# Will this change to a Trainium2 kernel pass its check?

The kernel runs 3 model parts in a row (eva02, sana, gemma270) on the 8 cores of one Trainium2 chip. It is written with Tile and Bass and kept as a source tree under src/, which a build step joins into one file. The check builds it, runs it in the instruction-level simulator with the race detector on, and compares the outputs with a reference. The source before the change passes.

## The change

~~~diff
--- a/src/eva02/attend.py
+++ b/src/eva02/attend.py
@@ -1,5 +1,5 @@
 from concourse import mybir
-from src.eva02 import peaks, qkv, rope
+from src.eva02 import norm_in, peaks, qkv, rope
 OP = mybir.AluOpType
 ACT = mybir.ActivationFunctionType
 SUMS = 7
@@ -57,29 +57,36 @@
     copy = m.nc.scalar.copy if lane is m.act else m.nc.vector.tensor_copy
     L.mixT_at.append(lane.mark(copy(L.mixT[:, tiles[0] * 128 : tiles[-1] * 128 + 128], ps)))
     m.bank_free(L.mixT_at[-1], bank)
-def run(m, L):
-    peaks.whole(m, L, 0, (0, 2))
-    peaks.half(m, L, 1, 0, (4, 5))
-    for tile in range(4):
-        qkv.project_v(m, L, tile)
+def run(m, L, biases):
+    peaks.half(m, L, 0, 0, (0, 1))
+    qkv.project_v(m, L, 0)
+    peaks.half(m, L, 0, 1, (4, 5))
+    peaks.join(m, L, 0)
+    norm_in.weight_parts(m, L, "v", biases, 3)
+    qkv.project_v(m, L, 1)
+    peaks.half(m, L, 1, 0, (0, 1))
+    norm_in.turn_weight_parts(m, L, "v", 6, m.act)
+    qkv.project_v(m, L, 2, 3)
+    peaks.half(m, L, 1, 1, (4, 5))
+    peaks.move(m, L, 0, 6, True, m.act)
+    qkv.correct_v(m, L, 0)
+    scores(m, L, 0)
     qkv.keep_v(m, L, 0, m.act)
+    rope.products(m, L, "q", 0, 1, 256, 512)
     qkv.project(m, L, "q", 4, 5)
-    peaks.half(m, L, 1, 1, (0, 1))
+    peaks.join(m, L, 1)
+    rope.combine(m, L, "q", 0, 4, m.act, 256, 512)
     qkv.project(m, L, "q", 6, 7)
     qkv.correct(m, L, "q", 1)
     rope.products_beside(m, L, "q", 1, 0)
-    peaks.move(m, L, 0, 4, True, m.act)
-    scores(m, L, 0)
-    peaks.join(m, L, 1)
     peaks.half(m, L, 2, 0, (5, 4))
-    for tile in (4, 5):
-        qkv.project_v(m, L, tile)
+    qkv.project_v(m, L, 4, 5)
     scores(m, L, 1)
     values(m, L, 0)
     peaks.move(m, L, 1, SUMS, False, m.act)
     peaks.half(m, L, 2, 1)
-    for tile in (6, 7):
-        qkv.project_v(m, L, tile)
+    qkv.project_v(m, L, 6, 7)
+    qkv.correct_v(m, L, 1)
     qkv.keep_v(m, L, 1, m.dve)
     scores(m, L, 2)
     values(m, L, 1)
--- a/src/eva02/layer.py
+++ b/src/eva02/layer.py
@@ -18,59 +18,60 @@
         setattr(L, name, {})
     L.bank_turn = -1
     L.p_at, L.p_free = [None] * 3, [None] * 3
-def projections(m, L, cols, strided):
+def projections(m, L, biases, strided):
     act, dve, pool = m.act, m.dve, m.pool
     warm.keep(m, 7, 6, m.const["hot_at"])
     norm_in.stats(m, L, 0, 1)
-    norm_in.scale(m, L, "k", dve, strided)
+    norm_in.scale(m, L, "k", dve, strided, range(4))
+    norm_in.scale(m, L, "k", pool, strided, range(4, 8))
     for tile, count in enumerate((8, 1, 2)):
         norm_in.turn(m, L, tile, act)
+        if tile == 1:
+            biases.turn(6)
         warm.keep(m, 7, count)
     norm_in.stats(m, L, 2, 3)
+    norm_in.turn(m, L, 3, act)
     qkv.project(m, L, "k", 0, 1)
     norm_in.scale(m, L, "q", pool, strided)
-    norm_in.turn(m, L, 3, act)
+    norm_in.turn(m, L, 4, act)
     qkv.project(m, L, "k", 2)
     norm_in.join(m, L, 0)
     norm_in.stats(m, L, 4)
-    norm_in.turn(m, L, 4, act)
+    norm_in.turn(m, L, 5, act)
     qkv.project(m, L, "k", 3)
     norm_in.token_parts(m, L, 0)
-    rope.over_std(m, L, 0, dve)
-    norm_in.stats(m, L, 5, 6, 7)
-    norm_in.turn_token_parts(m, L, 0, 6, act)
-    norm_in.turn(m, L, 5, act)
+    rope.over_std(m, L, 0, pool)
+    norm_in.turn(m, L, 6, act)
+    qkv.project(m, L, "k", 4)
+    norm_in.turn(m, L, 7, act)
+    norm_in.stats(m, L, 5)
+    norm_in.turn_token_parts(m, L, 0, 7, act)
+    qkv.project(m, L, "k", 5)
+    norm_in.weight_sums(m, L, "qk", strided, 6)
+    norm_in.weight_parts(m, L, "qk", biases, 6)
+    qkv.project(m, L, "k", 6)
+    norm_in.turn_weight_parts(m, L, "qk", 2, act)
+    norm_in.stats(m, L, 6, 7)
+    norm_in.scale(m, L, "v", pool, strided)
     rope.tables(m, L, 0, (6, 7), (act, act))
-    qkv.project(m, L, "k", 4)
-    norm_in.turn(m, L, 6, act)
-    qkv.project(m, L, "k", 5)
-    norm_in.turn(m, L, 7, act)
+    qkv.correct(m, L, "k", 0)
+    qkv.project(m, L, "q", 0, 1, 2, 3)
+    qkv.correct(m, L, "q", 0)
+    qkv.project(m, L, "k", 7)
     norm_in.join(m, L, 1)
-    norm_in.scale(m, L, "v", pool, strided)
-    norm_in.weight_sums(m, L, "qk", strided, 7)
-    cols.turn(6)
-    qkv.project(m, L, "k", 6)
+    rope.products(m, L, "q", 0, 1, 0, 256)
     norm_in.token_parts(m, L, 1)
     rope.over_std(m, L, 1, dve)
-    qkv.project(m, L, "k", 7)
     norm_in.turn_token_parts(m, L, 1, 6, act)
-    norm_in.weight_parts(m, L, "qk", cols, 7)
-    qkv.project(m, L, "q", 0, 1)
-    norm_in.turn_weight_parts(m, L, "qk", 1, act)
-    qkv.correct(m, L, "k", 0)
+    qkv.correct(m, L, "k", 1)
+    rope.combine(m, L, "q", 0, 7, act, 0, 256)
+    rope.tables(m, L, 1, (0, 1), (act, act))
     rope.products(m, L, "k", 0, 0)
-    rope.tables(m, L, 1, (2, 0), (act, act))
-    qkv.project(m, L, "q", 2, 3)
-    qkv.correct(m, L, "q", 0)
-    qkv.correct(m, L, "k", 1)
-    rope.products(m, L, "q", 0, 1)
-    norm_in.weight_sums(m, L, "v", strided, 7)
     rope.combine(m, L, "k", 0, 3, act)
-    rope.products(m, L, "k", 1, 2)
-    norm_in.weight_parts(m, L, "v", cols, 7)
-    rope.combine(m, L, "q", 0, 5, act)
-    rope.combine(m, L, "k", 1, 4, act)
-    norm_in.turn_weight_parts(m, L, "v", 7, act)
+    for a, bank in ((0, 6), (256, 4)):
+        rope.products(m, L, "k", 1, 2, a, a + 256)
+        rope.combine(m, L, "k", 1, bank, act, a, a + 256)
+    norm_in.weight_sums(m, L, "v", strided, 3)
     m.preload("Exp")
 def rest(m, L, cols, rows, with_piece, beside_norm, at_end):
     clear_old(m, L)
--- a/src/eva02/peaks.py
+++ b/src/eva02/peaks.py
@@ -15,15 +15,6 @@
         q, k = (L.arm[n][rows(h), :] for n in "qk")
         inst = m.nc.tensor.matmul(m.psum.bank(bank), q[:, tile * 128 : (tile + 1) * 128], k[:, half * 512 : half * 512 + 512], start=True, stop=True)
     L.scored[tile, half] = m.pe.mark(inst)
-def whole(m, L, tile, pairs):
-    for half in range(2):
-        score(m, L, tile, half, [pair + half for pair in pairs])
-    m.dve.wait(L.filled)
-    for h, pair in enumerate(pairs):
-        m.dve.wait(L.scored[tile, 1])
-        src = m.psum.banks(pair, 2).rearrange("p a b -> p (a b)")
-        L.rounded[tile] = m.dve.mark(m.nc.vector.tensor_reduce(L.spread[:, tile, 64 * h : 64 * h + 1], src, X, OP.max))
-        m.bank_free(L.rounded[tile], pair, pair + 1)
 def half(m, L, tile, half, banks=None):
     banks = banks or [next_bank(L), next_bank(L)]
     score(m, L, tile, half, banks)
--- a/src/eva02/qkv.py
+++ b/src/eva02/qkv.py
@@ -2,7 +2,7 @@
 from src.eva02 import norm_in
 OP = mybir.AluOpType
 ACT = mybir.ActivationFunctionType
-BANKS = {("k", 0): 3, ("k", 1): 4, ("q", 0): 5, ("q", 1): 6}
+BANKS = {("k", 0): 3, ("k", 1): 4, ("q", 0): 5, ("q", 1): 2}
 def project(m, L, n, *tiles):
     for tile in tiles:
         g, i = divmod(tile, 4)
@@ -16,15 +16,21 @@
     m.pe.wait(L.ax_at[g], L.aw_at[n])
     at, i = slice(g * 512, (g + 1) * 512), norm_in.NAMES.index(n)
     L.raw_at[n, g] = m.pe.mark(m.nc.tensor.matmul(m.psum.bank(BANKS[n, g]), L.aw[:, i, :], L.ax[:, at], start=False, stop=True, skip_group_check=True))
-def project_v(m, L, tile):
-    bank, at = 7 - tile // 4, slice(tile * 128, (tile + 1) * 128)
-    if tile % 4 == 0:
-        m.bank_wait(bank)
-    m.pe.wait(L.xT_at[tile], L.wg_at["v"], L.ax_at[tile // 4], L.aw_at["v"])
-    out = m.psum.bank(bank)[:, (tile % 4) * 128 : (tile % 4 + 1) * 128]
-    for k in range(8):
-        m.nc.tensor.matmul(out, L.xT[:, k, at], L.wg["v"][:, k, :], start=k == 0, stop=False)
-    L.v_done = m.pe.mark(m.nc.tensor.matmul(out, L.ax[:, at], L.aw[:, 2, :], start=False, stop=True))
+def project_v(m, L, *tiles):
+    for tile in tiles:
+        bank, at = 7 - tile // 4, slice(tile * 128, (tile + 1) * 128)
+        if tile % 4 == 0:
+            m.bank_wait(bank)
+        m.pe.wait(L.xT_at[tile], L.wg_at["v"])
+        out = m.psum.bank(bank)[:, (tile % 4) * 128 : (tile % 4 + 1) * 128]
+        for k in range(8):
+            m.nc.tensor.matmul(out, L.xT[:, k, at], L.wg["v"][:, k, :], start=tile % 4 + k == 0, stop=False, skip_group_check=True)
+def correct_v(m, L, g):
+    m.pe.wait(L.ax_at[g], L.aw_at["v"])
+    for tile in range(4 * g, 4 * g + 4):
+        out = m.psum.bank(7 - g)[:, (tile % 4) * 128 : (tile % 4 + 1) * 128]
+        inst = m.nc.tensor.matmul(out, L.ax[:, tile * 128 : (tile + 1) * 128], L.aw[:, 2, :], start=False, stop=True, skip_group_check=True)
+    L.v_done = m.pe.mark(inst)
 def keep_v(m, L, g, lane):
     lane.wait(L.v_done, L.va_ones, L.rstd_at[g])
     bank, tiles = 7 - g, range(4 * g, 4 * g + 4)
--- a/src/eva02/rope.py
+++ b/src/eva02/rope.py
@@ -21,13 +21,14 @@
         lane.wait(m.pe.mark(inst))
         L.tables_at[g].append(lane.mark(copy(L.trigT[:, i, g * 512 : (g + 1) * 512], m.psum.bank(bank))))
         m.bank_free(L.tables_at[g][-1], bank)
-def products(m, L, n, g, slot):
+def products(m, L, n, g, slot, a=0, b=512):
     v, dve = m.nc.vector, m.dve
-    dve.wait(L.raw_at[n, g], L.tables_at[g], L.turn_free.get(slot))
-    x = m.psum.bank(BANKS[n, g]).unsqueeze(1).to_broadcast([128, 2, 512])
-    done = dve.mark(v.tensor_tensor(L.t[:, slot, :, :], x, L.trigT[:, :, g * 512 : (g + 1) * 512], OP.mult))
+    dve.wait(L.raw_at[n, g], L.tables_at[g], L.turn_free.get(slot) if a == 0 else None)
+    x = m.psum.bank(BANKS[n, g])[:, a:b].unsqueeze(1).to_broadcast([128, 2, b - a])
+    done = dve.mark(v.tensor_tensor(L.t[:, slot, :, a:b], x, L.trigT[:, :, g * 512 + a : g * 512 + b], OP.mult))
     L.products_at[n, g] = (slot, done)
-    m.bank_free(done, BANKS[n, g])
+    if b == 512:
+        m.bank_free(done, BANKS[n, g])
 def products_beside(m, L, n, g, slot):
     at, g_ = slice(g * 512, (g + 1) * 512), m.nc.gpsimd
     m.act.wait(L.raw_at[n, g])
@@ -38,15 +39,15 @@
     for i in range(2):
         done = m.pool.mark(g_.tensor_tensor(L.t[:, slot, i, :], x, L.trigT[:, i, at], OP.mult))
     L.products_at[n, g] = (slot, done)
-def combine(m, L, n, g, bank, lane):
-    at, t = slice(g * 512, (g + 1) * 512), m.nc.tensor
+def combine(m, L, n, g, bank, lane, a=0, b=512):
+    t, out = m.nc.tensor, m.psum.bank(bank)[:, 0 : b - a]
     slot, done = L.products_at[n, g]
     m.pe.wait(done, m.const["eye_at"])
     m.bank_wait(bank)
-    t.matmul(m.psum.bank(bank), m.const["eye"], L.t[:, slot, 0, :], start=True, stop=False)
-    summed = L.turn_free[slot] = m.pe.mark(t.matmul(m.psum.bank(bank), m.const["swap"], L.t[:, slot, 1, :], start=False, stop=True))
+    t.matmul(out, m.const["eye"], L.t[:, slot, 0, a:b], start=True, stop=False)
+    summed = L.turn_free[slot] = m.pe.mark(t.matmul(out, m.const["swap"], L.t[:, slot, 1, a:b], start=False, stop=True))
     lane.wait(summed)
     copy = m.nc.scalar.copy if lane is m.act else m.nc.vector.tensor_copy
-    L.arm_at[n, g] = lane.mark(copy(L.arm[n][:, at], m.psum.bank(bank)))
+    L.arm_at[n, g] = lane.mark(copy(L.arm[n][:, g * 512 + a : g * 512 + b], out))
     m.bank_free(L.arm_at[n, g], bank)
 
--- a/src/schedule.py
+++ b/src/schedule.py
@@ -10,7 +10,8 @@
 from src.gemma270.plan import Plan as GemmaPlan, cols as gemma_cols, load_cache, loads as gemma_loads
 from src.sana import layer as sana, norm_in, qkv as sana_qkv
 from src.sana.plan import Plan as SanaPlan, loads as sana_loads
-EVA_COLS = [("eva02_g_m", 8), ("eva02_b_m", 8), ("eva02_g_hid", 11), ("eva02_b_hid", 11), ("eva02_b_q", 1), ("eva02_b_k", 1), ("eva02_b_v", 1)]
+EVA_COLS = [("eva02_g_m", 8), ("eva02_b_m", 8), ("eva02_g_hid", 11), ("eva02_b_hid", 11)]
+BIASES = [("eva02_b_q", 1), ("eva02_b_k", 1), ("eva02_b_v", 1)]
 SANA_COLS = [("sana_g_a", 9), ("sana_b_a", 9), ("sana_g_m", 9), ("sana_b_m", 9), ("sana_b_q", 9), ("sana_b_mup", 12)]
 ROWS = [("eva02_b_gate", 0, 0), ("sana_b_o", 0, 1344), ("eva02_b_up", 32, 0), ("sana_b_mdown", 32, 1344)]
 ROWS += [("sana_b_k", 64, 0), ("sana_b_v", 64, 1152), ("eva02_b_o", 96, 0), ("eva02_b_down", 96, 1024)]
@@ -32,6 +33,7 @@
     G = GemmaPlan(m, S.y)
     shelf = Shelf(m.sbuf, "c", "const")
     consts.place(m, shelf)
+    biases = consts.Columns(m, shelf, "b", BIASES)
     cols = consts.Columns(m, shelf, "e", EVA_COLS)
     scols = consts.Columns(m, shelf, "s", SANA_COLS)
     gcols = consts.Columns(m, shelf, "g", gemma_cols())
@@ -43,6 +45,8 @@
     with m.section("eva02_sana"):
         consts.load(m, m.act)
         tokens.load_all(m, E, lambda: strided.load(m.sp))
+        biases.clear()
+        biases.load(m.act)
         consts.build(m)
         for x in (cols, scols, gcols):
             x.clear()
@@ -50,9 +54,9 @@
         eva02.begin(m, E)
         eva02.fill(m, E)
         rows.clear()
-        eva02.projections(m, E, cols, strided)
+        eva02.projections(m, E, biases, strided)
         hello = m.exchange.hello(E.arm_at["k", 1])
-        attend.run(m, E)
+        attend.run(m, E, biases)
         m.preload("Sqrt")
         small = [lambda: rows.load(m.sp, ROWS), lambda: scols.load(m.sp), lambda: gcols.load(m.sp), lambda: tokens.load_own(m, E)]
         for load, upto in zip(small, ("e_gate0", "e_up0", "e_gate1", "e_up1")):
@@ -63,6 +67,7 @@
         load_cache(m, G, "v", [], [0])
         m.sp.wait(hello)
         project.trade(m, E, rows, lambda: turn_keys((0, 1), (3, 6), m.dve, m.act)())
+        cols.turn(7)
         scols.turn(4)
         gcols.turn(5)
         m.sp.wait(m.exchange.sent["mix"])
~~~

## Review

The change moves bias columns, splits rope products and regroups PSUM accumulation in eva02. Which files does src/ hold, and where are they?

~~~text
$ wc -l src/*
     1 src/NAME
   206 src/build.py
    57 src/common/arena.py
   107 src/common/consts.py
    27 src/common/dense.py
    73 src/common/exchange.py
    77 src/common/machine.py
    33 src/common/norm.py
     3 src/common/order.py
    25 src/common/pair.py
    59 src/common/stream.py
    42 src/common/turn.py
     6 src/common/warm.py
   110 src/eva02/attend.py
    13 src/eva02/config.py
    62 src/eva02/ffn.py
    26 src/eva02/hidden.py
   108 src/eva02/layer.py
    96 src/eva02/norm_in.py
    47 src/eva02/peaks.py
    65 src/eva02/plan.py
    35 src/eva02/project.py
    40 src/eva02/qkv.py
    51 src/eva02/rope.py
    35 src/eva02/tokens.py
    77 src/gemma270/attend.py
    17 src/gemma270/cache.py
     8 src/gemma270/config.py
    77 src/gemma270/ffn.py
    27 src/gemma270/layer.py
    47 src/gemma270/plan.py
    28 src/gemma270/project.py
    76 src/gemma270/qkv.py
    22 src/gemma270/rms.py
    15 src/gemma270/tables.py
    12 src/main.py
    14 src/sana/config.py
    38 src/sana/ffn.py
    44 src/sana/layer.py
    37 src/sana/mix.py
    16 src/sana/norm_in.py
    46 src/sana/plan.py
    40 src/sana/project.py
    63 src/sana/qkv.py
   102 src/schedule.py
  2210 total
~~~

The list shows src/common/consts.py at 107 lines, which the change uses through Columns for the new biases object. How do Columns.clear and load use memory and queues?

~~~text
$ cat -n src/common/consts.py | sed -n '1,80p'
1	import numpy as np
2	from concourse import mybir
3	from src.common.arena import BF16, FP32, Shelf
4	from src.common.machine import Batch
5	OP = mybir.AluOpType
6	def swap_matrix():
7	    p = np.zeros((128, 128), np.float32)
8	    for i in range(0, 128, 2):
9	        p[i + 1, i] = -1.0
10	        p[i, i + 1] = 1.0
11	    return p
12	def place(m, shelf):
13	    c = m.const
14	    c["raw"] = shelf.put("raw", [128, 256], FP32)
15	    c["eye32"] = c["raw"][:, 0:128]
16	    c["pair"] = shelf.put("pair", [128, 256], BF16)
17	    c["eye"], c["swap"] = c["pair"][:, 0:128], c["pair"][:, 128:256]
18	    for name, n, dtype in (("ones", 128, BF16), ("zero", 8, FP32), ("eps", 1, FP32), ("eps_sana", 1, FP32)):
19	        c[name] = shelf.put(name, [128, n], dtype)
20	    c["hot"] = shelf.put("hot", [128, 4, 128], BF16)
21	    c["spare_row"] = c["hot"].rearrange("p a b -> p (a b)")
22	def load(m, lane):
23	    table = m.nc.inline_tensor(np.concatenate([np.eye(128, dtype=np.float32), swap_matrix()], axis=1), name="eye_swap")
24	    batch = Batch(m.tc, "eye_load")
25	    batch.add(lane, m.const["raw"], table[:, :])
26	    m.preload("Sqrt")
27	    m.const["eye32_at"] = batch.all
28	def build(m):
29	    nc, c = m.nc, m.const
30	    for name, value in (("ones", 1.0), ("zero", 0.0), ("eps", 1e-6), ("eps_sana", 1e-5)):
31	        c["ones_at"] = m.pool.mark(nc.gpsimd.memset(c[name], value))
32	    hot = c["hot"]
33	    m.dve.wait(m.dve.mark(nc.vector.memset(hot, 0.0)))
34	    for i in range(4):
35	        c["hot_at"] = m.dve.mark(nc.vector.memset(hot[32 * i : 32 * i + 1, i, :], 1.0))
36	    m.act.wait(c["eye32_at"])
37	    c["eye_at"] = m.act.mark(nc.scalar.copy(c["pair"], c["raw"]))
38	class Rows:
39	    def __init__(self, m, shelf, width):
40	        self.m = m
41	        self.t = shelf.put("rows", [128, width], BF16)
42	        self.at = {}
43	    def clear(self):
44	        self.zeroed = self.m.pool.mark(self.m.nc.gpsimd.memset(self.t, 0.0))
45	    def load(self, lane, names):
46	        batch = Batch(self.m.tc, "rows")
47	        lane.wait(self.zeroed)
48	        for name, part, col in names:
49	            source = self.m.ins[name]
50	            n = source.shape[0]
51	            batch.add(lane, self.t[part : part + 1, col : col + n], source[:].unsqueeze(0))
52	            self.at[name] = (part, col)
53	        self.loaded = batch.all
54	    def row(self, name, a, b):
55	        part, col = self.at[name]
56	        self.m.pe.wait(self.loaded, self.m.const["hot_at"])
57	        return self.m.const["hot"][:, part // 32, :], self.t[:, col + a : col + b]
58	class Columns:
59	    def __init__(self, m, shelf, group, names):
60	        self.m, self.at, self.group = m, {}, group
61	        total = 0
62	        for name, n in names:
63	            self.at[name] = (total, n)
64	            total += n
65	        self.total = total
66	        self.raw = shelf.put(f"stage_{group}", [128, 128], BF16)
67	        self.t = shelf.put(f"cols_{group}", [128, total], FP32)
68	    def clear(self):
69	        self.zeroed = self.m.pool.mark(self.m.nc.gpsimd.memset(self.raw, 0.0))
70	    def load(self, lane):
71	        batch = Batch(self.m.tc, f"cols_{self.group}")
72	        lane.wait(self.zeroed)
73	        for name, (at, n) in self.at.items():
74	            source = self.m.ins[name]
75	            if len(source.shape) == 2:
76	                source = source[0, :]
77	            whole = source.shape[0] // 128
78	            batch.add(lane, self.raw[at : at + whole, :], source[0 : whole * 128].rearrange("(n p) -> n p", p=128))
79	            if whole < n:
80	                batch.add(lane, self.raw[at + whole : at + n, :], source[-128 + source.shape[0] :].unsqueeze(0))
~~~

consts.py lines 58-80 show that Columns makes a 128 by 128 BF16 stage and zeroes it on Pool before loading, and lines 23-27 show one load batch. What does Columns.turn wait on, how does it use its bank, and on which engine does it copy?

~~~text
$ cat -n src/common/consts.py | sed -n '80,107p'
80	                batch.add(lane, self.raw[at + whole : at + n, :], source[-128 + source.shape[0] :].unsqueeze(0))
81	        self.loaded = batch.all
82	    def turn(self, bank):
83	        m = self.m
84	        m.pe.wait(self.loaded, m.const["eye_at"])
85	        m.bank_wait(bank)
86	        out = m.psum.half_words(bank, self.total)
87	        done = m.pe.mark(m.nc.tensor.transpose(out, self.raw[0 : self.total, :], m.const["eye"][0 : self.total, 0 : self.total]))
88	        m.act.wait(done)
89	        self.ready = m.act.mark(m.nc.scalar.copy(self.t, out))
90	        m.bank_free(self.ready, bank)
91	    def col(self, name, i):
92	        at, n = self.at[name]
93	        assert i < n
94	        return self.t[:, at + i : at + i + 1]
95	class Strided:
96	    def __init__(self, m, shelf, gain, shift):
97	        self.m, self.names = m, (gain, shift)
98	        self.raw = shelf.put("strided_raw", [128, 2, 8], BF16)
99	    def load(self, lane):
100	        batch = Batch(self.m.tc, "strided")
101	        for i, name in enumerate(self.names):
102	            batch.add(lane, self.raw[:, i, :], self.m.ins[name].rearrange("(p k) -> p k", k=8))
103	        self.loaded = batch.all
104	    def gain(self, k):
105	        return self.raw[:, 0, k : k + 1]
106	    def shift(self, k):
107	        return self.raw[:, 1, k : k + 1]
~~~

The change adds correct_v and a start flag raised once for four tiles in qkv.py, with the group check skipped. How do the present project, correct and project_v raise start and stop, and which waits stand there?

~~~text
$ cat -n src/eva02/qkv.py | sed -n '1,40p'
1	from concourse import mybir
2	from src.eva02 import norm_in
3	OP = mybir.AluOpType
4	ACT = mybir.ActivationFunctionType
5	BANKS = {("k", 0): 3, ("k", 1): 4, ("q", 0): 5, ("q", 1): 6}
6	def project(m, L, n, *tiles):
7	    for tile in tiles:
8	        g, i = divmod(tile, 4)
9	        if i == 0:
10	            m.bank_wait(BANKS[n, g])
11	        m.pe.wait(L.xT_at[tile], L.wg_at[n])
12	        out = m.psum.bank(BANKS[n, g])[:, i * 128 : (i + 1) * 128]
13	        for k in range(8):
14	            m.nc.tensor.matmul(out, L.wg[n][:, k, :], L.xT[:, k, tile * 128 : (tile + 1) * 128], start=i + k == 0, stop=False, skip_group_check=True)
15	def correct(m, L, n, g):
16	    m.pe.wait(L.ax_at[g], L.aw_at[n])
17	    at, i = slice(g * 512, (g + 1) * 512), norm_in.NAMES.index(n)
18	    L.raw_at[n, g] = m.pe.mark(m.nc.tensor.matmul(m.psum.bank(BANKS[n, g]), L.aw[:, i, :], L.ax[:, at], start=False, stop=True, skip_group_check=True))
19	def project_v(m, L, tile):
20	    bank, at = 7 - tile // 4, slice(tile * 128, (tile + 1) * 128)
21	    if tile % 4 == 0:
22	        m.bank_wait(bank)
23	    m.pe.wait(L.xT_at[tile], L.wg_at["v"], L.ax_at[tile // 4], L.aw_at["v"])
24	    out = m.psum.bank(bank)[:, (tile % 4) * 128 : (tile % 4 + 1) * 128]
25	    for k in range(8):
26	        m.nc.tensor.matmul(out, L.xT[:, k, at], L.wg["v"][:, k, :], start=k == 0, stop=False)
27	    L.v_done = m.pe.mark(m.nc.tensor.matmul(out, L.ax[:, at], L.aw[:, 2, :], start=False, stop=True))
28	def keep_v(m, L, g, lane):
29	    lane.wait(L.v_done, L.va_ones, L.rstd_at[g])
30	    bank, tiles = 7 - g, range(4 * g, 4 * g + 4)
31	    src = m.psum.bank(bank).rearrange("p (t h e) -> p t h e", t=4, h=2)
32	    if lane is m.act:
33	        for tile in tiles:
34	            out = L.va[:, tile, :, 0:64]
35	            L.va_at[g] = m.act.mark(m.nc.scalar.activation(out, src[:, tile % 4, :, :], ACT.Identity, bias=m.const["zero"][:, 0:1], scale=L.rstd[:, tile : tile + 1]))
36	    else:
37	        over = L.rstd[:, tiles[0] : tiles[-1] + 1].unsqueeze(2).to_broadcast([128, 4, 64])
38	        for h in range(2):
39	            L.va_at[g] = lane.mark(lane.e.tensor_tensor(L.va[:, tiles[0] : tiles[-1] + 1, h, 0:64], src[:, :, h, :], over, OP.mult))
40	    m.bank_free(L.va_at[g], bank)
~~~

The change adds banks and engine orders, so wait, mark, bank_wait and bank_free decide the hazards. How does src/common/machine.py keep the waits and the bank owners?

~~~text
$ cat -n src/common/machine.py | sed -n '1,77p'
1	from contextlib import contextmanager
2	from concourse import mybir
3	from src.common import arena
4	class Lane:
5	    def __init__(self, tc, engine, name):
6	        self.e = engine
7	        self.sem = tc.alloc_semaphore(f"{name}_count")
8	        self.n, self.seen, self.section = 0, {}, None
9	    def enter(self, section):
10	        self.n, self.section = 0, section
11	        self.seen = {k: v for k, v in self.seen.items() if k[1] is None}
12	    def mark(self, inst):
13	        inst.then_inc(self.sem, 1)
14	        self.n += 1
15	        return (self.sem, self.n, self.section)
16	    @property
17	    def so_far(self):
18	        return (self.sem, self.n, self.section)
19	    def wait(self, *marks):
20	        for m in marks:
21	            if isinstance(m, list):
22	                self.wait(*m)
23	            elif m is not None and m[2] in (None, self.section):
24	                sem, value, section = m
25	                key = (id(sem), section)
26	                if self.seen.get(key, 0) < value:
27	                    self.e.wait_ge(sem, value)
28	                    self.seen[key] = value
29	class Batch:
30	    def __init__(self, tc, name):
31	        self.sem = tc.alloc_semaphore(name)
32	        self.n = 0
33	    def add(self, lane, out, in_):
34	        lane.e.dma_start(out=out, in_=in_).then_inc(self.sem, 16)
35	        self.n += 16
36	    @property
37	    def all(self):
38	        return (self.sem, self.n, None)
39	class Machine:
40	    def __init__(self, tc, ins):
41	        nc = tc.nc
42	        self.tc, self.nc, self.ins = tc, nc, ins
43	        self.pe = Lane(tc, nc.tensor, "pe")
44	        self.act = Lane(tc, nc.scalar, "act")
45	        self.dve = Lane(tc, nc.vector, "dve")
46	        self.pool = Lane(tc, nc.gpsimd, "pool")
47	        self.sp = Lane(tc, nc.sync, "sp")
48	        self.lanes = (self.pe, self.act, self.dve, self.pool, self.sp)
49	        self.sbuf = arena.Sbuf(nc)
50	        self.psum = arena.Psum(nc)
51	        self.const = {}
52	        self.stream = None
53	        self.exchange = None
54	    @contextmanager
55	    def section(self, name):
56	        done = {}
57	        for lane in self.lanes:
58	            lane.enter(name)
59	        self.psum.free = [None] * 8
60	        before = {i.name for i in self.nc.all_instructions()}
61	        with self.tc.tile_critical(name=name, done=done):
62	            self.also, self.named = {}, []
63	            yield self
64	            body = [i for i in self.nc.all_instructions() if i.name not in before]
65	            mine = [*self.sbuf.touched(body), self.psum.t[:], *self.named]
66	            for lane in self.lanes[:4]:
67	                if lane.n:
68	                    done[(lane.sem, lane.n)] = mine
69	            for (sem, value, _), tensors in self.also.items():
70	                done[(sem, value)] = tensors
71	    def preload(self, function):
72	        self.nc.scalar.preload_act_table(getattr(mybir.ActivationFunctionType, function))
73	    def bank_wait(self, bank):
74	        self.pe.wait(self.psum.free[bank])
75	    def bank_free(self, mark, *banks):
76	        for b in banks:
77	            self.psum.free[b] = mark
~~~

The change splits products and combine by columns in rope.py and drops the turn_free wait for a above 0. How do over_std and tables feed them, and what does turn_free guard?

~~~text
$ cat -n src/eva02/rope.py | sed -n '1,51p'
1	from concourse import mybir
2	from src.eva02.qkv import BANKS
3	OP = mybir.AluOpType
4	def over_std(m, L, g, lane):
5	    at = slice(g * 4, g * 4 + 4)
6	    lane.wait(L.trig_at, L.rstd_at[g])
7	    over = L.rstd[:, at].unsqueeze(2).unsqueeze(3).to_broadcast([128, 4, 32, 2])
8	    for i in range(2):
9	        dst = L.wide[:, at, i, :].rearrange("p t (d r) -> p t d r", r=2)
10	        L.wide_at[g] = lane.mark(lane.e.tensor_tensor(dst, L.trig[:, i, at, :].unsqueeze(3).to_broadcast([128, 4, 32, 2]), over, OP.mult))
11	def tables(m, L, g, banks, lanes):
12	    m.pe.wait(L.wide_at[g], m.const["eye_at"])
13	    L.tables_at[g] = []
14	    for i, (bank, lane) in enumerate(zip(banks, lanes)):
15	        copy = m.nc.scalar.copy if lane is m.act else m.nc.vector.tensor_copy
16	        m.bank_wait(bank)
17	        for t in range(4):
18	            for h in range(2):
19	                out = m.psum.bank(bank)[64 * h : 64 * h + 64, t * 128 : (t + 1) * 128]
20	                inst = m.nc.tensor.matmul(out, L.wide[:, 4 * g + t, i, :], m.const["eye"], start=True, stop=True)
21	        lane.wait(m.pe.mark(inst))
22	        L.tables_at[g].append(lane.mark(copy(L.trigT[:, i, g * 512 : (g + 1) * 512], m.psum.bank(bank))))
23	        m.bank_free(L.tables_at[g][-1], bank)
24	def products(m, L, n, g, slot):
25	    v, dve = m.nc.vector, m.dve
26	    dve.wait(L.raw_at[n, g], L.tables_at[g], L.turn_free.get(slot))
27	    x = m.psum.bank(BANKS[n, g]).unsqueeze(1).to_broadcast([128, 2, 512])
28	    done = dve.mark(v.tensor_tensor(L.t[:, slot, :, :], x, L.trigT[:, :, g * 512 : (g + 1) * 512], OP.mult))
29	    L.products_at[n, g] = (slot, done)
30	    m.bank_free(done, BANKS[n, g])
31	def products_beside(m, L, n, g, slot):
32	    at, g_ = slice(g * 512, (g + 1) * 512), m.nc.gpsimd
33	    m.act.wait(L.raw_at[n, g])
34	    x = L.x[:, 0, 0:512]
35	    copied = m.act.mark(m.nc.scalar.copy(x, m.psum.bank(BANKS[n, g])))
36	    m.bank_free(copied, BANKS[n, g])
37	    m.pool.wait(copied, L.tables_at[g], L.turn_free.get(slot))
38	    for i in range(2):
39	        done = m.pool.mark(g_.tensor_tensor(L.t[:, slot, i, :], x, L.trigT[:, i, at], OP.mult))
40	    L.products_at[n, g] = (slot, done)
41	def combine(m, L, n, g, bank, lane):
42	    at, t = slice(g * 512, (g + 1) * 512), m.nc.tensor
43	    slot, done = L.products_at[n, g]
44	    m.pe.wait(done, m.const["eye_at"])
45	    m.bank_wait(bank)
46	    t.matmul(m.psum.bank(bank), m.const["eye"], L.t[:, slot, 0, :], start=True, stop=False)
47	    summed = L.turn_free[slot] = m.pe.mark(t.matmul(m.psum.bank(bank), m.const["swap"], L.t[:, slot, 1, :], start=False, stop=True))
48	    lane.wait(summed)
49	    copy = m.nc.scalar.copy if lane is m.act else m.nc.vector.tensor_copy
50	    L.arm_at[n, g] = lane.mark(copy(L.arm[n][:, at], m.psum.bank(bank)))
51	    m.bank_free(L.arm_at[n, g], bank)
~~~

The change drops peaks.whole and uses half, join and move with tile 0. How do half, join and move in src/eva02/peaks.py use L.arm_at, the banks and the peak columns?

~~~text
$ cat -n src/eva02/peaks.py | sed -n '1,47p'
1	from concourse import mybir
2	OP = mybir.AluOpType
3	X = mybir.AxisListType.X
4	BANKS = (4, 5, 6)
5	def rows(h):
6	    return slice(64 * h, 64 * h + 64)
7	def next_bank(L):
8	    L.bank_turn = getattr(L, "bank_turn", -1) + 1
9	    return BANKS[L.bank_turn % len(BANKS)]
10	def score(m, L, tile, half, banks):
11	    m.pe.wait(L.arm_at["q", tile // 4], L.arm_at["k", half])
12	    for bank in banks:
13	        m.bank_wait(bank)
14	    for h, bank in enumerate(banks):
15	        q, k = (L.arm[n][rows(h), :] for n in "qk")
16	        inst = m.nc.tensor.matmul(m.psum.bank(bank), q[:, tile * 128 : (tile + 1) * 128], k[:, half * 512 : half * 512 + 512], start=True, stop=True)
17	    L.scored[tile, half] = m.pe.mark(inst)
18	def whole(m, L, tile, pairs):
19	    for half in range(2):
20	        score(m, L, tile, half, [pair + half for pair in pairs])
21	    m.dve.wait(L.filled)
22	    for h, pair in enumerate(pairs):
23	        m.dve.wait(L.scored[tile, 1])
24	        src = m.psum.banks(pair, 2).rearrange("p a b -> p (a b)")
25	        L.rounded[tile] = m.dve.mark(m.nc.vector.tensor_reduce(L.spread[:, tile, 64 * h : 64 * h + 1], src, X, OP.max))
26	        m.bank_free(L.rounded[tile], pair, pair + 1)
27	def half(m, L, tile, half, banks=None):
28	    banks = banks or [next_bank(L), next_bank(L)]
29	    score(m, L, tile, half, banks)
30	    for h, bank in enumerate(banks):
31	        m.dve.wait(L.scored[tile, half])
32	        L.peak_at[tile, half] = m.dve.mark(m.nc.vector.tensor_reduce(L.peak[:, tile, h, half : half + 1], m.psum.bank(bank), X, OP.max))
33	        m.bank_free(L.peak_at[tile, half], bank)
34	def join(m, L, tile):
35	    m.dve.wait(L.peak_at[tile, 1], L.filled)
36	    first, second = L.peak[:, tile, :, 0], L.peak[:, tile, :, 1]
37	    L.rounded[tile] = m.dve.mark(m.nc.vector.tensor_tensor(L.spread[:, tile, 0:128:64], first, second, OP.max))
38	def move(m, L, tile, bank, fresh, lane):
39	    m.pe.wait(L.rounded[tile], L.filled)
40	    if fresh:
41	        m.bank_wait(bank)
42	    out = m.psum.bank(bank)[:, 384:512]
43	    lane.wait(m.pe.mark(m.nc.tensor.matmul(out, L.spread[:, tile, :], m.const["eye"], start=fresh, stop=True, skip_group_check=True)))
44	    copy = m.nc.scalar.copy if lane is m.act else m.nc.vector.tensor_copy
45	    L.row_at[tile] = lane.mark(copy(L.peaks[:, tile * 128 : (tile + 1) * 128], out))
46	    if fresh:
47	        m.bank_free(L.row_at[tile], bank)
~~~

The change inserts biases into schedule.py on the const shelf and moves cols.turn. Where do the shelves lie, and what precedes eva02.begin?

~~~text
$ cat -n src/schedule.py | sed -n '1,80p'
1	from concourse import mybir
2	from src.common import consts, order
3	from src.common.arena import Shelf
4	from src.common.exchange import Exchange
5	from src.common.machine import Machine
6	from src.common.stream import Stream
7	from src.eva02 import attend, layer as eva02, project, tokens
8	from src.eva02.plan import Plan as EvaPlan, loads as eva_loads
9	from src.gemma270 import cache, layer as gemma, tables as gemma_tables
10	from src.gemma270.plan import Plan as GemmaPlan, cols as gemma_cols, load_cache, loads as gemma_loads
11	from src.sana import layer as sana, norm_in, qkv as sana_qkv
12	from src.sana.plan import Plan as SanaPlan, loads as sana_loads
13	EVA_COLS = [("eva02_g_m", 8), ("eva02_b_m", 8), ("eva02_g_hid", 11), ("eva02_b_hid", 11), ("eva02_b_q", 1), ("eva02_b_k", 1), ("eva02_b_v", 1)]
14	SANA_COLS = [("sana_g_a", 9), ("sana_b_a", 9), ("sana_g_m", 9), ("sana_b_m", 9), ("sana_b_q", 9), ("sana_b_mup", 12)]
15	ROWS = [("eva02_b_gate", 0, 0), ("sana_b_o", 0, 1344), ("eva02_b_up", 32, 0), ("sana_b_mdown", 32, 1344)]
16	ROWS += [("sana_b_k", 64, 0), ("sana_b_v", 64, 1152), ("eva02_b_o", 96, 0), ("eva02_b_down", 96, 1024)]
17	def store(nc, pid, out, sent, own, a=0, b=128):
18	    if a == 0:
19	        nc.sync.dma_start(out=order.blocks(out[:, :])[0], in_=own)
20	    target = out[:, :].rearrange("(p s) d -> p s d", s=8)
21	    source = sent.rearrange("(s p) d -> p s d", s=8)
22	    nc.sync.dma_start(out=target[a:b, 1:8], in_=source[a:b, 1:8], cond=pid == 0)
23	def program(tc, ins, outs):
24	    nc = tc.nc
25	    y0_all = nc.dram_tensor("y0_all", [1024, 1024], outs[0].dtype)[:, :]
26	    y1_all = nc.dram_tensor("y1_all", [1024, 1152], outs[0].dtype)[:, :]
27	    m = Machine(tc, ins)
28	    m.stream, m.exchange = Stream(m), Exchange(m)
29	    m.stream.plan(eva_loads(ins) + sana_loads(ins) + gemma_loads(ins))
30	    E = EvaPlan(m)
31	    S = SanaPlan(m, E.y)
32	    G = GemmaPlan(m, S.y)
33	    shelf = Shelf(m.sbuf, "c", "const")
34	    consts.place(m, shelf)
35	    cols = consts.Columns(m, shelf, "e", EVA_COLS)
36	    scols = consts.Columns(m, shelf, "s", SANA_COLS)
37	    gcols = consts.Columns(m, shelf, "g", gemma_cols())
38	    rows = consts.Rows(m, shelf, 2496)
39	    strided = consts.Strided(m, shelf, "eva02_g_a", "eva02_b_a")
40	    def turn_keys(groups, banks, *lanes):
41	        back = [cache.turn_keys(m, G, n, bank) for n, bank in zip(groups, banks)]
42	        return lambda: [write(lane) for write, lane in zip(back, lanes)]
43	    with m.section("eva02_sana"):
44	        consts.load(m, m.act)
45	        tokens.load_all(m, E, lambda: strided.load(m.sp))
46	        consts.build(m)
47	        for x in (cols, scols, gcols):
48	            x.clear()
49	        cols.load(m.sp)
50	        eva02.begin(m, E)
51	        eva02.fill(m, E)
52	        rows.clear()
53	        eva02.projections(m, E, cols, strided)
54	        hello = m.exchange.hello(E.arm_at["k", 1])
55	        attend.run(m, E)
56	        m.preload("Sqrt")
57	        small = [lambda: rows.load(m.sp, ROWS), lambda: scols.load(m.sp), lambda: gcols.load(m.sp), lambda: tokens.load_own(m, E)]
58	        for load, upto in zip(small, ("e_gate0", "e_up0", "e_gate1", "e_up1")):
59	            m.stream.issue(upto=upto)
60	            load()
61	        m.stream.issue(upto="e_up2")
62	        load_cache(m, G, "k", E.early_free)
63	        load_cache(m, G, "v", [], [0])
64	        m.sp.wait(hello)
65	        project.trade(m, E, rows, lambda: turn_keys((0, 1), (3, 6), m.dve, m.act)())
66	        scols.turn(4)
67	        gcols.turn(5)
68	        m.sp.wait(m.exchange.sent["mix"])
69	        m.stream.issue(upto="e_down3")
70	        take = lambda i, view, out, mark: norm_in.take(m, S, i, view, out, mark)
71	        at_end = lambda: sana_qkv.begin(m, rows, ("k", 0), ("k", 1))
72	        eva02.rest(m, E, cols, rows, take, lambda: turn_keys([2], [7], m.act), at_end)
73	        load_cache(m, G, "v", [E.own_free], [1])
74	        def beside_norm():
75	            there.append(m.exchange.to_first("y0", y0_all, E.y, [at for _, at in E.y_at]))
76	            return turn_keys((3, 8), (7, 6), m.act, m.act)
77	        there = []
78	        sana.to_state(m, S, scols, rows, E.y_at, beside_norm, lambda: gemma_tables.build(m, G, gcols))
79	        sana.from_state(m, S, scols, rows, lambda: turn_keys((4, 5, 6, 7), (7, 1, 2, 3), m.dve, m.dve, m.dve, m.dve))
80	        m.stream.issue()
~~~

schedule.py lines 33-39 put every column stage on one const shelf. Hazards now named: bank 5 holds raw q group 0 until products of 256:512 while peaks.half takes (4, 5); const shelf size. How does arena.py size shelves and banks?

~~~text
$ cat -n src/common/arena.py | sed -n '1,57p'
1	from concourse import mybir
2	FP32, BF16 = mybir.dt.float32, mybir.dt.bfloat16
3	WIDTH = {FP32: 4, BF16: 2}
4	BASE, END = 16512, 228320
5	SLOT_BYTES, SLOTS = 7168, 15
6	REGIONS = {
7	    "const": 10624,
8	    "ring": SLOT_BYTES * SLOTS,
9	    "early": 34816,
10	    "mail": 15680,
11	}
12	REGIONS["work"] = END - BASE - sum(REGIONS.values())
13	def region_start(name):
14	    at = BASE
15	    for key, size in REGIONS.items():
16	        if key == name:
17	            return at
18	        at += size
19	    raise KeyError(name)
20	class Sbuf:
21	    def __init__(self, nc):
22	        self.nc = nc
23	        self.placed = {}
24	        nc.alloc_sbuf_tensor("slab", [128, END - BASE], mybir.dt.uint8)
25	        assert nc.sbuf_base == END, nc.sbuf_base
26	    def place(self, name, shape, dtype, region, offset):
27	        n = WIDTH[dtype]
28	        for d in shape[1:]:
29	            n *= d
30	        assert offset % 32 == 0 and offset + n <= REGIONS[region], f"{name}: {offset}+{n} > {REGIONS[region]}"
31	        at = region_start(region) + offset
32	        self.placed[name] = self.nc.alloc_sbuf_tensor_at(name, list(shape), dtype, offset=at)[:]
33	        return self.placed[name]
34	    def touched(self, instructions):
35	        aps = [getattr(a, "bass_ap", None) for i in instructions for a in (*i.ins, *i.outs)]
36	        names = {a.tensor.name for a in aps if a is not None}
37	        return [t for t in self.placed.values() if t.tensor.name in names]
38	class Shelf:
39	    def __init__(self, sbuf, prefix, region, offset=0):
40	        self.sbuf, self.prefix, self.region, self.at = sbuf, prefix, region, offset
41	    def put(self, name, shape, dtype):
42	        n = WIDTH[dtype]
43	        for d in shape[1:]:
44	            n *= d
45	        t = self.sbuf.place(f"{self.prefix}_{name}", shape, dtype, self.region, self.at)
46	        self.at += -(-n // 32) * 32
47	        return t
48	class Psum:
49	    def __init__(self, nc):
50	        self.t = nc.alloc_psum_tensor("banks", [128, 8, 512], FP32)
51	        self.free = [None] * 8
52	    def bank(self, b, cols=512):
53	        return self.t[:, b, 0:cols]
54	    def banks(self, b, n):
55	        return self.t[:, b : b + n, :]
56	    def half_words(self, b, cols=1024):
57	        return self.t[:, b, :].bitcast(BF16)[:, 0:cols]
~~~

arena.py asserts offset plus size within region const of 10624 bytes and gives 8 PSUM banks in one tensor, with bank() returning 512 columns by default. The new bias stage and columns take 288 bytes of the const shelf, and the shorter EVA columns give 32 back. Which other placements take the const, mail or early regions?

~~~text
$ grep -rnE '"const"|"mail"|"early"|def cols|Shelf\(|\.place\(' src
src/sana/plan.py:9:        w = Shelf(m.sbuf, "s", "work")
src/sana/plan.py:20:        w2 = Shelf(m.sbuf, "s", "work", mark)
src/sana/plan.py:25:        w3 = Shelf(m.sbuf, "s", "work", mark)
src/schedule.py:33:    shelf = Shelf(m.sbuf, "c", "const")
src/schedule.py:34:    consts.place(m, shelf)
src/common/arena.py:7:    "const": 10624,
src/common/arena.py:9:    "early": 34816,
src/common/arena.py:10:    "mail": 15680,
src/common/arena.py:45:        t = self.sbuf.place(f"{self.prefix}_{name}", shape, dtype, self.region, self.at)
src/common/stream.py:14:        ring = m.sbuf.place("ring", [128, arena.SLOTS, arena.SLOT_BYTES // 2], BF16, "ring", 0)
src/common/exchange.py:23:        t = self.m.sbuf.place(name, shape, dtype, "mail", self.at)
src/gemma270/plan.py:10:        self.k = s.place("g_k", [128, C.SEQS, C.TILES, 2, 128], BF16, "early", 0)
src/gemma270/plan.py:11:        self.v = s.place("g_v", [128, C.SEQS, C.TILES, 2, 128], BF16, "early", 17408)
src/gemma270/plan.py:12:        w = Shelf(s, "g", "work", 33792)
src/gemma270/plan.py:27:def cols():
src/eva02/plan.py:7:        self.x = place("e_x", [128, 8, C.D], BF16, "early", 0)
src/eva02/plan.py:8:        self.xT = place("e_xT", [128, C.KT, C.TOKENS], BF16, "early", 16384)
src/eva02/plan.py:9:        w = Shelf(s, "e", "work")
src/eva02/plan.py:36:        self.own = place("e_own", [128, C.D], BF16, "early", 32768)
src/eva02/plan.py:38:        f = Shelf(s, "f", "work")
~~~

eva02/plan.py lines 7-8 and gemma270/plan.py lines 10-11, from the grep, put g_k and g_v over e_x and e_xT in region early, so cache loads must wait for their last readers. Where do lines 80-110 of src/eva02/attend.py set early_free, and which banks and marks do the later steps take?

~~~text
$ cat -n src/eva02/attend.py | sed -n '78,110p'
78	    values(m, L, 0)
79	    peaks.move(m, L, 1, SUMS, False, m.act)
80	    peaks.half(m, L, 2, 1)
81	    for tile in (6, 7):
82	        qkv.project_v(m, L, tile)
83	    qkv.keep_v(m, L, 1, m.dve)
84	    scores(m, L, 2)
85	    values(m, L, 1)
86	    divide(m, L, 0)
87	    L.early_free = [L.v_done, L.products_at["q", 1][1]]
88	    m.stream.done("e_qkv", L.v_done)
89	    L.mixT_at = []
90	    for tile in range(1, TILES):
91	        s = 2 * tile
92	        if tile + 1 < TILES:
93	            peaks.join(m, L, tile + 1)
94	        if tile + 2 < TILES:
95	            peaks.half(m, L, tile + 2, 0)
96	        scores(m, L, s + 1)
97	        if tile == 1:
98	            rope.combine(m, L, "q", 1, peaks.next_bank(L), m.act)
99	        values(m, L, s)
100	        if tile + 1 < TILES:
101	            peaks.move(m, L, tile + 1, SUMS, False, m.act if tile < 6 else m.dve)
102	        if tile + 2 < TILES:
103	            peaks.half(m, L, tile + 2, 1)
104	        if tile + 1 < TILES:
105	            scores(m, L, s + 2)
106	        if tile == 6:
107	            turn_mix(m, L, (0, 1, 2, 3, 4, 5), 4, m.dve)
108	        values(m, L, s + 1)
109	        divide(m, L, tile)
110	    turn_mix(m, L, (6, 7), 5, m.dve)
~~~

attend.py lines 87-88 show early_free and the e_qkv release both resting on v_done, which the change raises in correct_v after every x-tile product on PE. qkv.py lines 13-18 raise start once per bank in project, close it with stop in correct and skip the group check in both; the new project_v and correct_v copy this for v. Bank 5 decides the case: products keeps raw q in bank 5 unfreed until b is 512, while half takes banks 4 and 5 earlier. How does the check on the changed kernel come out?

## Verdict

1. The change splits rope.products and rope.combine by columns. Raw q group 0 lies in bank 5 (BANKS in qkv.py). Columns 0:256 are read in projections, columns 256:512 only in attend.run.
2. Before, one products call read all 512 columns before peaks.half took banks (4, 5).
3. Now peaks.half(0, 1, (4, 5)) and peaks.half(1, 1, (4, 5)) precede rope.products of 256:512. score waits on psum.free[5], but products frees bank 5 only at b == 512, so nothing protects the second half. score writes all 512 columns with start=True (peaks.py line 16).
4. No race: PE waited for the first products in combine, DVE waits on scored before reading, and the next score in bank 5 waits on the free of products. The second products therefore reads finite scores of tile 1 as raw q, and q columns 256:512 (tiles 2 and 3) come out wrong.
5. Closed: v raises start once in a bank, as project does for q and k; keep_v waits on v_done, marked after correct_v. Split k frees bank 4 before its second combine. early_free rests on v_done and the Pool products. Const: 9920 of 10624 bytes even with 128 gemma columns. Waits name earlier marks, so no cycle was found.
6. Open: the tolerance, not seen; likely exceeded.

Forecast: wrong values.

## The check

~~~text
tile_stack_eva02_sana_gemma270.py: 43 modules, 2059 lines
Relative error of output 0 in the simulator: 7.457e-01
Relative error of output 1 in the simulator: 4.906e-01
Relative error of output 2 in the simulator: 4.933e-01
E   AssertionError: relative error 7.456915e-01 > 2e-2 in output 0
E   assert 0.7456914921170178 < 0.02
1 failed
~~~

## Finding the cause

The check gave wrong values: relative errors of 0.746, 0.491 and 0.493 in outputs 0, 1 and 2 against a limit of 0.02, which settles the tolerance. Do the outputs match once the second-half peaks of tiles 0 and 1 take bank 2 in place of bank 5?

The message names a relative error of 0.746 in output 0, above 2e-2. Raw q group 0 lies in bank 5. The change has rope.products read its columns 0:256 in projections and 256:512 in attend.run, after keep_v. Between the two, peaks.half(m, L, 0, 1, (4, 5)) and peaks.half(m, L, 1, 1, (4, 5)) write scores over bank 5 with start=True and all 512 columns (peaks.py line 16 before the change). bank_wait(5) does not protect the half still unread, because products calls bank_free only when b is 512. DVE then multiplies scores by the rotary tables, so q of tiles 2 and 3 is wrong. Bank 2 is empty there: turn_weight_parts frees it before, and scores(0) and project of q group 1 wait on it afterwards.

~~~diff
--- a/src/eva02/attend.py
+++ b/src/eva02/attend.py
@@ -60,14 +60,14 @@
 def run(m, L, biases):
     peaks.half(m, L, 0, 0, (0, 1))
     qkv.project_v(m, L, 0)
-    peaks.half(m, L, 0, 1, (4, 5))
+    peaks.half(m, L, 0, 1, (4, 2))
     peaks.join(m, L, 0)
     norm_in.weight_parts(m, L, "v", biases, 3)
     qkv.project_v(m, L, 1)
     peaks.half(m, L, 1, 0, (0, 1))
     norm_in.turn_weight_parts(m, L, "v", 6, m.act)
     qkv.project_v(m, L, 2, 3)
-    peaks.half(m, L, 1, 1, (4, 5))
+    peaks.half(m, L, 1, 1, (4, 2))
     peaks.move(m, L, 0, 6, True, m.act)
     qkv.correct_v(m, L, 0)
     scores(m, L, 0)
~~~

The check should pass. Bank 5 keeps raw q until its second half is read, and bank 2 goes from turn_weight_parts to the two peak reductions, then to scores(0) and q group 1, each behind bank_wait. Likely cost: scores(0) waits for the second reduction.

~~~text
tile_stack_eva02_sana_gemma270.py: 43 modules, 2059 lines
Relative error of output 0 in the simulator: 4.547e-03
Relative error of output 1 in the simulator: 4.138e-03
Relative error of output 2 in the simulator: 5.546e-03
1 passed
~~~

The fix was run again with one part left out at a time (lines of the changed kernel):
- src/eva02/attend.py:63: needed; without it: E   AssertionError: relative error 7.465109e-01 > 2e-2 in output 0
- src/eva02/attend.py:70: needed; without it: E   AssertionError: relative error 7.456915e-01 > 2e-2 in output 0

## Why

The changed kernel gave wrong values because raw q group 0 in PSUM bank 5 was overwritten before rope.products read its columns 256:512. In src/eva02/attend.py, peaks.half for tiles 0 and 1, half 1, took banks (4, 5) ahead of that read. bank_wait(5) gave no protection: it takes the mark recorded so far, and products records its free of bank 5 only at b == 512. Output 0 had a relative error of 0.746 against a limit of 0.02. Moving both calls to banks (4, 2) passed with 0.0045; leaving out either edit failed again at about 0.746, so each overwrite alone suffices.

Here the outputs matched where the next writer of bank 5 was issued after the products call reading its last raw q columns, and failed where a peak score was issued before that call.

Read before the verdict: src/common/consts.py:1-80, src/common/consts.py:80-107, src/eva02/qkv.py:1-40, src/common/machine.py:1-77, src/eva02/rope.py:1-51, src/eva02/peaks.py:1-47, src/schedule.py:1-80, src/common/arena.py:1-57, src/eva02/attend.py:78-110.
